# Will this change to a Trainium2 kernel pass its check?

The kernel runs 3 model parts in a row (w2v, aftf, olmo1) on the 8 cores of one Trainium2 chip. It is written with Tile and Bass and kept as a source tree under src/, which a build step joins into one file. The check builds it, runs it in the instruction-level simulator with the race detector on, and compares the outputs with a reference. The source before the change passes.

## The change

~~~diff
--- a/src/aftf/mix.py
+++ b/src/aftf/mix.py
@@ -10,13 +10,13 @@
     for k in range(8):
         step = nc.tensor.matmul(ps, lhsT=a[w][:, k, :], rhs=x[:, k], start=k == 0 and bias_row is None, stop=k == 7)
     return ps, s.pe.tick(step)
-def flip(K, s, bank, src, dst, ready):
-    nc, ps = K.nc, K.A.half(bank)
+def flip(K, s, ps, src, dst, ready):
+    nc = K.nc
     s.pe.wait(ready)
     for r in range(4):
         step = nc.tensor.transpose(ps[:, 128 * r : 128 * r + 128], src[:, 128 * r : 128 * r + 128], K.A["ident"][:, :])
     s.dve.wait(s.pe.tick(step))
-    return s.dve.tick(nc.vector.tensor_copy(dst[:, :, :], ps[:, 0:512].rearrange("p (r f) -> p r f", r=4)))
+    return s.dve.tick(nc.vector.tensor_copy(dst[:, :, :], ps.rearrange("p (r f) -> p r f", r=4)))
 def weigh(K, s, bank, src, ready):
     nc = K.nc
     s.pe.wait(ready)
@@ -37,15 +37,15 @@
         v, full = project(K, s, 1, "wv2")
         s.dve.wait(full, heavy)
         both = s.dve.tick(nc.vector.scalar_tensor_tensor(out=hvT[:, :], in0=v, scalar=vec[:, BV : BV + 1], in1=heT[:, :], op0=ALU.add, op1=ALU.mult))
-        he = flip(K, s, 4, heT, heN, heavy)
+        he = flip(K, s, a.half(3)[:, 0:512], heT, heN, heavy)
         q, full = project(K, s, 2, "wq2")
         s.act.wait(full)
         gate = s.act.tick(nc.scalar.activation(out=sig[:, :], in_=q, func=ACTF.Sigmoid, bias=vec[:, BQ : BQ + 1], scale=1.0))
-        hv = flip(K, s, 5, hvT, hvN, both)
-        s.dve.wait(weigh(K, s, 6, heN, he))
-        part = s.dve.tick(nc.vector.reciprocal(rden[:, :], a.bank(6)))
-        s.dve.wait(weigh(K, s, 7, hvN, hv), part)
-        part = s.dve.tick(nc.vector.tensor_tensor(out=rden[:, :], in0=rden[:, :], in1=a.bank(7), op=ALU.mult))
+        hv = flip(K, s, a.half(3)[:, 512:1024], hvT, hvN, both)
+        s.dve.wait(weigh(K, s, 4, heN, he))
+        part = s.dve.tick(nc.vector.reciprocal(rden[:, :], a.bank(4)))
+        s.dve.wait(weigh(K, s, 5, hvN, hv), part)
+        part = s.dve.tick(nc.vector.tensor_tensor(out=rden[:, :], in0=rden[:, :], in1=a.bank(5), op=ALU.mult))
         s.dve.wait(part, gate)
         dst = a["mix2_s"][:, :, :].rearrange("p s (h i) -> p h s i", h=2)
         for h in range(2):
@@ -53,6 +53,6 @@
             step = nc.vector.tensor_tensor(out=dst[:, h], in0=two(rden), in1=two(sig), op=ALU.mult)
         s.dve.tick(step)
         s.last(s.pe, a["x1_d"], a["wk2"], a["wv2"], a["wq2"], a["bkrow"], a["ones"], a["ident"], a["nearT"])
-        s.last(s.dve, heT, hvT, sig, heN, hvN, rden, a["mix2_s"], vec, m, *a.pair)
+        s.last(s.dve, heT, hvT, sig, heN, hvN, rden, a["mix2_s"], vec, m, *a.pair[0:3])
         s.last(s.act, heT, sig, vec, m, a.pair[1])
 
--- a/src/aftf/near.py
+++ b/src/aftf/near.py
@@ -13,7 +13,7 @@
             s.pool.wait(ready)
             masked.append(s.pool.tick(nc.gpsimd.affine_select(out=diag, in_=diag, pattern=[[-1, 128]], compare_op=ALU.is_ge, fill=0.0, base=0, channel_multiplier=1)))
         for r in range(4):
-            ps = a.half(6 + r % 2)
+            ps = a.half(4 + r % 2)
             s.pe.wait(*masked, *emptied[r - 2 : r - 1])
             for t in range(r, 4):
                 step = nc.tensor.transpose(ps[:, 128 * t : 128 * t + 128], pos[:, t, 128 * r : 128 * r + 128], a["ident"][:, :])
@@ -21,5 +21,5 @@
             emptied.append(s.dve.tick(nc.vector.tensor_copy(nearT[:, r, 128 * r : 512], ps[:, 128 * r : 512])))
         s.last(s.pe, pos, a["ident"])
         s.last(s.act, m)
-        s.last(s.dve, nearT, a.pair[3])
+        s.last(s.dve, nearT, a.pair[2])
 
--- a/src/common/mlp.py
+++ b/src/common/mlp.py
@@ -3,41 +3,56 @@
 def chunks(T):
     n = 8 if 8 * T <= 512 else 4
     return [(r, n) for r in range(0, 8, n)]
-def up(K, p, tiles=range(4)):
-    nc, a = K.nc, K.A
-    h, w, hid, T = a[p.hd], a[p.wup], a[p.hid], p.T
-    steps = [(j, r0, nr) for j in tiles for r0, nr in chunks(T)]
-    used = a.pair[0 : (min(len(steps), 4) + 1) // 2]
-    with section(K, "up_" + p.hid) as s:
-        gelus = []
-        for i, (j, r0, nr) in enumerate(steps):
-            ps = a.bank(i % 4)[:, 0 : nr * T]
-            s.pe.wait(*gelus[i - 4 : i - 3])
+class Banks:
+    def __init__(self, K, s):
+        self.K, self.s, self.i, self.emptied = K, s, 0, []
+    def take(self, n):
+        self.s.pe.wait(*self.emptied[-2:-1] if self.i > 1 else ())
+        self.i += 1
+        return self.K.A.bank(6 + (self.i - 1) % 2)[:, 0:n]
+    def give(self, mark):
+        self.emptied.append(mark)
+        return mark
+def up(K, s, p, banks, tiles):
+    nc, a, T = K.nc, K.A, p.T
+    h, w, hid = a[p.hd], a[p.wup], a[p.hid]
+    for j in tiles:
+        for r0, nr in chunks(T):
+            ps = banks.take(nr * T)
             for k in range(8):
                 cols = h[:, r0 : r0 + nr, T * k : T * k + T]
                 mm = nc.tensor.matmul(ps, lhsT=w[:, k, 128 * j : 128 * j + 128], rhs=cols, start=k == 0, stop=k == 7)
             s.act.wait(s.pe.tick(mm))
-            b = a[p.vec][:, p.bup + j : p.bup + j + 1]
-            gelus.append(s.act.tick(nc.scalar.activation(out=hid[:, j, r0 * T : r0 * T + nr * T], in_=ps, func=ACTF.Gelu_apprx_tanh, bias=b)))
-        s.last(s.pe, h, w)
-        s.last(s.act, hid, a[p.vec], *used)
-def down(K, p, tiles=range(8)):
-    nc, a = K.nc, K.A
-    w, hid, out, T = a[p.wdn], a[p.hid], a[p.ps], p.T
-    steps = [(j, r0, nr) for j in tiles for r0, nr in chunks(T)]
-    used = a.pair[2 : 2 + (min(len(steps), 4) + 1) // 2]
-    with section(K, "down_" + p.hid) as s:
-        emptied = []
-        for i, (j, r0, nr) in enumerate(steps):
-            ps = a.bank(4 + i % 4)[:, 0 : nr * T]
-            s.pe.wait(*emptied[i - 4 : i - 3])
+            b, out = a[p.vec][:, p.bup + j : p.bup + j + 1], hid[:, j, r0 * T : r0 * T + nr * T]
+            banks.give(s.act.tick(nc.scalar.activation(out=out, in_=ps, func=ACTF.Gelu_apprx_tanh, bias=b)))
+            yield
+def down(K, s, p, banks, tiles):
+    nc, a, T = K.nc, K.A, p.T
+    w, hid, out = a[p.wdn], a[p.hid], a[p.ps]
+    s.pe.wait(*banks.emptied[-1:])
+    for j in tiles:
+        for r0, nr in chunks(T):
+            ps = banks.take(nr * T)
             for k in range(4):
                 mm = nc.tensor.matmul(ps, lhsT=w[:, k, 128 * j : 128 * j + 128], rhs=hid[:, k, r0 * T : r0 * T + nr * T], start=k == 0, stop=k == 3)
-            e, copy = ((s.dve, nc.vector.tensor_copy), (s.act, nc.scalar.copy))[i % 2]
+            e, copy = ((s.dve, nc.vector.tensor_copy), (s.act, nc.scalar.copy))[banks.i % 2]
             e.wait(s.pe.tick(mm))
-            dst, src = out[:, r0 : r0 + nr, T * j : T * j + T], ps.rearrange("p (s t) -> p s t", t=T)
-            emptied.append(e.tick(copy(dst, src)))
-        s.last(s.pe, w, hid)
-        for e in (s.dve, s.act):
-            s.last(e, out, *used)
+            banks.give(e.tick(copy(out[:, r0 : r0 + nr, T * j : T * j + T], ps.rearrange("p (s t) -> p s t", t=T))))
+            yield
+def run(K, p, ups=(), downs=(), beside=None, loads=()):
+    a = K.A
+    with section(K, f"mlp_{p.hid}_{len(ups)}{len(downs)}") as s:
+        banks, other = Banks(K, s), beside and beside(K, s)
+        for n, steps in ((2, up(K, s, p, banks, ups)), (1, down(K, s, p, banks, downs))):
+            for i, _ in enumerate(steps):
+                if banks.i == 1:
+                    K.stream.put(K, s, loads, (s.pe, 1))
+                for _ in range(n if other else 0):
+                    other.step()
+        if other:
+            other.close()
+        s.last(s.pe, *([a[p.hd], a[p.wup]] if ups else []), *([a[p.wdn]] if downs else []), a[p.hid])
+        s.last(s.act, a[p.hid], *([a[p.vec]] if ups else []), a.pair[3], *([a[p.ps]] if downs else []))
+        if downs:
+            s.last(s.dve, a[p.ps], a.pair[3])
 
--- a/src/common/section.py
+++ b/src/common/section.py
@@ -16,7 +16,8 @@
                 self.engine.wait_ge(clock.sem, n)
 class Section:
     def __init__(self, nc, sems, done):
-        self.done, self.at_end = done, []
+        self.done, self.at_end, self.loads = done, [], {}
+        self.sp = Clock(nc.sync, None)
         self.clocks = [Clock(getattr(nc, e), s) for e, s in zip(ENGINES, sems)]
         self.pe, self.act, self.dve, self.pool = self.clocks
     def free(self, mark, *tensors):
--- a/src/common/stream.py
+++ b/src/common/stream.py
@@ -1,20 +1,23 @@
-from src.common.section import whole
+from src.common.section import section, whole
 RING = 4
 class Stream:
     def __init__(self, tc):
         self.ring = [tc.alloc_semaphore(f"load{i}") for i in range(RING)]
         self.turn = 0
+    def put(self, K, s, loads, *marks):
+        s.sp.wait(*marks)
+        for tensor, dst, src in loads:
+            sem = self.ring[self.turn % RING]
+            n = s.loads.get(sem.num, 0)
+            if self.turn >= RING:
+                K.nc.sync.wait_ge(sem, n)
+            s.loads[sem.num] = n + 16
+            K.nc.sync.dma_start(out=dst, in_=src).then_inc(sem, 16)
+            s.done.setdefault((sem, n + 16), []).append(whole(tensor))
+            self.turn += 1
     def issue(self, K, name, loads):
-        done, count = {}, [0] * RING
-        with K.tc.tile_critical(name="load_" + name, done=done):
-            for tensor, dst, src in loads:
-                i = self.turn % RING
-                if self.turn >= RING:
-                    K.nc.sync.wait_ge(self.ring[i], count[i])
-                count[i] += 16
-                K.nc.sync.dma_start(out=dst, in_=src).then_inc(self.ring[i], 16)
-                done.setdefault((self.ring[i], count[i]), []).append(whole(tensor))
-                self.turn += 1
+        with section(K, "load_" + name) as s:
+            self.put(K, s, loads)
 def folded(K, name, src, k=8):
     t = K.A[name]
     return t, whole(t), K.ins[src][:, :].rearrange("(p k) n -> p k n", k=k)
--- a/src/olmo1/plan.py
+++ b/src/olmo1/plan.py
@@ -3,8 +3,8 @@
 GATE_AT = (0, 46, 86, 70)
 DOWN_AT = (26, 34, 181, 143)
 PLAN = {
-    **{f"gate{i}": (GATE_AT[i] * KB, (128, 2, 8, 256), BF16, (6, 6, 12, 13)[i], 16) for i in range(4)},
-    **{f"upw{i}": (GATE_AT[i] * KB + 8 * KB, (128, 2, 8, 256), BF16, (6, 6, 12, 13)[i], 16) for i in range(4)},
+    **{f"gate{i}": (GATE_AT[i] * KB, (128, 2, 8, 256), BF16, (8, 9, 12, 13)[i], 16) for i in range(4)},
+    **{f"upw{i}": (GATE_AT[i] * KB + 8 * KB, (128, 2, 8, 256), BF16, (8, 9, 12, 13)[i], 16) for i in range(4)},
     **{f"dn{i}": (DOWN_AT[i] * KB, (128, 8, 2, 256), BF16, (15, 15, 14, 14)[i], 17) for i in range(4)},
     "z3_s": (67 * KB, (128, 16, 32), BF16, 15, 16),
     "z3_d": (135 * KB, (128, 8, 512), BF16, 15, 16),
--- a/src/schedule.py
+++ b/src/schedule.py
@@ -26,58 +26,52 @@
     load_(K, "first", load.first(K))
     load.vectors(K)
     consts.make(K)
-    load_(K, "second", load.second(K) + aftf_load.early(K))
-    load.biases(K)
-    aftf_load.vectors(K)
-    olmo1_load.vectors(K)
     with exchange.round_of(K, 8, "h0_d0", "h0_d1", "mixA_d", "mixB_d", "hA_d", "hB_d", "pA_d", "x1_d"):
+        w2v_enter.run(K, 0)
+        load.cast(K)
         for b in range(2):
-            w2v_enter.run(K, b)
             project.columns(K, w2v_enter.COLUMNS[b])
-            exchange.gather(K, a[f"h0_d{b}"][:, :, :], a[f"h0_s{b}"][:, :, :].rearrange("p k t -> p (k t)"))
+            gather_rows(K, f"h0_d{b}", f"h0_s{b}")
+            if b == 0:
+                w2v_enter.run(K, 1)
+        qkv.run(K, 0)
+        qkv.run(K, 1, load.second(K) + aftf_load.early(K))
+        load.biases(K)
         load.residual(K)
-        qkv.run(K, 0)
-        qkv.run(K, 1)
         attend.run(K, w2v.A, (0, 1))
-        exchange.scatter(K, a["mixA_d"][:, :, :], a["mixA_s"][:, :, :])
-        attend.run(K, w2v.B, (0,))
+        scatter(K, "mixA_d", "mixA_s")
+        aftf_load.vectors(K)
+        olmo1_load.vectors(K)
         aftf_load.biases(K)
         project.run(K, A)
         project.columns(K, A)
-        exchange.gather(K, a["hA_d"][:, :, :], a["hA_s"][:, :, :].rearrange("p k t -> p (k t)"))
-        attend.run(K, w2v.B, (1,))
-        exchange.scatter(K, a["mixB_d"][:, :, :], a["mixB_s"][:, :, :])
-        mlp.up(K, A)
-        load_(K, "olmo1_0", olmo1_load.gate_up(K, 0) + olmo1_load.gate_up(K, 1))
-        mlp.down(K, A)
-        exchange.scatter(K, a["pA_d"][:, :, :], a["pA_s"][:, :, :])
+        gather_rows(K, "hA_d", "hA_s")
+        mlp.run(K, A, range(4), range(8), beside=lambda K, s: attend.Attend(K, s, w2v.B, (0, 1)))
+        scatter(K, "pA_d", "pA_s")
+        scatter(K, "mixB_d", "mixB_s")
+        near.run(K)
         project.run(K, B)
+        finish.run(K, A)
+        load_(K, "aftf_late", aftf_load.late(K) + olmo1_load.gate_up(K, 0))
+        enter.run(K, a["yA"])
         project.columns(K, B)
-        exchange.gather(K, a["hB_d"][:, :, :], a["hB_s"][:, :, :].rearrange("p k t -> p (k t)"))
-        near.run(K)
-        load_(K, "aftf_late", aftf_load.late(K))
-        finish.run(K, A)
-        enter.run(K, a["yA"])
-        mlp.up(K, B, (0, 1))
+        gather_rows(K, "hB_d", "hB_s")
         project.columns(K, aftf_groups.ENTER)
-        exchange.gather(K, a["x1_d"][:, :, :], a["x1_s"][:, :, :].rearrange("p k t -> p (k t)"))
-    mlp.up(K, B, (2, 3))
+        gather_rows(K, "x1_d", "x1_s")
+    mlp.run(K, B, range(4), loads=olmo1_load.gate_up(K, 1))
     with exchange.round_of(K, 5, "y0_root", "mix2_d", "h2_d", "p2_d", "pB_d"):
+        mix.run(K)
+        scatter(K, "mix2_d", "mix2_s")
         stores.send_stripes(K, a["y0_root"], w2v.A.stripes, a["yA"])
-        mlp.down(K, B, (0, 1))
-        mix.run(K)
-        exchange.scatter(K, a["mix2_d"][:, :, :], a["mix2_s"][:, :, :])
-        mlp.down(K, B, (2, 3, 4))
+        mlp.run(K, B, downs=(0, 1, 2, 3, 4))
         project.run(K, C)
-        mlp.down(K, B, (5, 6))
+        mlp.run(K, B, downs=(5, 6))
         project.columns(K, C)
-        exchange.gather(K, a["h2_d"][:, :, :], a["h2_s"][:, :, :].rearrange("p k t -> p (k t)"))
-        mlp.down(K, B, (7,))
-        exchange.scatter(K, a["pB_d"][:, :, :], a["pB_s"][:, :, :])
-        load_(K, "olmo1_2", olmo1_load.gate_up(K, 2) + olmo1_load.gate_up(K, 3))
-        mlp.up(K, C)
-        mlp.down(K, C)
-        exchange.scatter(K, a["p2_d"][:, :, :], a["p2_s"][:, :, :])
+        gather_rows(K, "h2_d", "h2_s")
+        mlp.run(K, B, downs=(7,))
+        scatter(K, "pB_d", "pB_s")
+        mlp.run(K, C, range(4), range(8), loads=olmo1_load.gate_up(K, 2) + olmo1_load.gate_up(K, 3))
+        scatter(K, "p2_d", "p2_s")
     with exchange.round_of(K, 3, "y0_root", "y1_root", "z3_d"):
         finish.run(K, B)
         load_(K, "olmo1_4", olmo1_load.down(K, 0) + olmo1_load.down(K, 1) + olmo1_load.down(K, 2) + olmo1_load.down(K, 3))
@@ -89,7 +83,7 @@
         stores.send_stripes(K, a["y1_root"], ((0, 1), (256, 1)), a["y2"])
     down.selector(K)
     with exchange.round_of(K, 6, "res3", "hid3_d0", "hid3_d1", "hid3_d2", "hid3_d3", "y2_root"):
-        exchange.scatter(K, a["res3"][:, :, :], a["y2c"][:, :, :])
+        scatter(K, "res3", "y2c")
         for q in range(4):
             gateup.quarter(K, q)
             exchange.gather(K, a[f"hid3_d{q}"][:, :, :], a[f"hid3_s{q}"][:, :, :].rearrange("p j t -> p (j t)"))
@@ -98,4 +92,8 @@
         down.run(K)
         stores.send_columns(K, a["y2_root"], a["y3"])
     stores.store(K, 2, a["y2_root"])
+def gather_rows(K, dst, src):
+    exchange.gather(K, K.A[dst][:, :, :], K.A[src][:, :, :].rearrange("p k t -> p (k t)"))
+def scatter(K, dst, src):
+    exchange.scatter(K, K.A[dst][:, :, :], K.A[src][:, :, :])
 
--- a/src/w2v/attend.py
+++ b/src/w2v/attend.py
@@ -10,25 +10,32 @@
         stop = min(end, (q // 256 + 1) * 256)
         yield q - g.spans[b][0], q // 256, q % 256 // 32, (stop - q) // 32
         q = stop
-def run(K, g, blocks):
-    a, todo = K.A, [u for b in blocks for u in units(g, b)]
-    n = len(todo)
-    ends = {sum(u[0] <= b for u in todo): b for b in blocks}
-    with section(K, f"attend{g.name}{blocks[0]}") as s:
-        exps, scaled, flipped, copied = [], [], [], []
-        for i in range(n + 5):
-            if i < n:
-                exps.append(weigh(K, s, g, todo[i], i, exps[i - 2 : i - 1], flipped[i - 4 : i - 3]))
-            if 0 <= i - 1 < n:
-                scaled.append(scale(K, s, i - 1, exps[i - 1]))
-            if 0 <= i - 3 < n:
-                flipped.append(flip(K, s, i - 3, scaled[i - 3], copied[i - 5 : i - 4]))
-            if 0 <= i - 4 < n:
-                copied.append(copy(K, s, todo[i - 4], i - 4, flipped[i - 4]))
-            if i - 4 in ends:
-                mix(K, s, g, ends[i - 4], copied[i - 6 : i - 4])
+class Attend:
+    def __init__(self, K, s, g, blocks):
+        self.K, self.s, self.g, self.blocks, self.i = K, s, g, blocks, 0
+        self.todo = [u for b in blocks for u in units(g, b)]
+        self.ends = {sum(u[0] <= b for u in self.todo): b for b in blocks}
+        self.exps, self.scaled, self.flipped, self.copied, self.mixed = [], [], [], [], []
+    def step(self):
+        K, s, g, i, n, copied = self.K, self.s, self.g, self.i, len(self.todo), self.copied
+        if i < n:
+            self.exps.append(weigh(K, s, g, self.todo[i], i, self.exps[i - 2 : i - 1], self.flipped[i - 4 : i - 3]))
+        if 0 <= i - 1 < n:
+            self.scaled.append(scale(K, s, i - 1, self.exps[i - 1]))
+        if 0 <= i - 3 < n:
+            self.flipped.append(flip(K, s, i - 3, self.scaled[i - 3], copied[i - 4 : i - 3]))
+        if 0 <= i - 4 < n:
+            copied.append(copy(K, s, self.todo[i - 4], i - 4, self.flipped[i - 4]))
+        if i - 4 in self.ends:
+            self.mixed.append(mix(K, s, g, self.ends[i - 4], copied[i - 6 : i - 4], self.mixed[-1:]))
+        self.i += 1
+        return self.i < n + 5
+    def close(self):
+        while self.step():
+            pass
+        s, g, a, blocks = self.s, self.g, self.K.A, self.blocks
         s.last(s.pe, a["q" + g.name], a["kT"], a["v"], a["ident"], *(a[f"p{i}"] for i in range(4)), *(a[f"pT{2 * b + e}"] for b in blocks for e in range(2)))
-        s.last(s.dve, a[f"mix{g.name}_s"], a["att1"], a.pair[2], a.pair[3])
+        s.last(s.dve, a[f"mix{g.name}_s"], a["att1"], a.pair[2])
         s.last(s.act, a.pair[0], a.pair[1], a.pair[2])
 def weigh(K, s, g, unit, i, pair_free, p_free):
     nc, a = K.nc, K.A
@@ -52,7 +59,7 @@
     s.dve.wait(s.dve.tick(nc.vector.reciprocal(st[:, 2:3], st[:, 1:2])))
     return s.dve.tick(nc.vector.tensor_scalar(out=p[:, :], in0=p[:, :], scalar1=st[:, 2:3], scalar2=None, op0=ALU.mult))
 def flip(K, s, i, ready, bank_free):
-    nc, p, ps = K.nc, K.A[f"p{i % 4}"], K.A.half(4 + i % 2)
+    nc, p, ps = K.nc, K.A[f"p{i % 4}"], K.A.half(4)
     s.pe.wait(ready, *bank_free)
     for r in range(5):
         step = nc.tensor.transpose(ps[:, 128 * r : 128 * r + 128], p[:, 128 * r : 128 * r + 128], K.A["ident"][:, :])
@@ -60,17 +67,17 @@
 def copy(K, s, unit, i, ready):
     nc, a = K.nc, K.A
     b, e, _, c = unit
-    cols = a.half(4 + i % 2)[:, 0:640].rearrange("p (r t) -> p r t", r=5)
+    cols = a.half(4)[:, 0:640].rearrange("p (r t) -> p r t", r=5)
     clock, put = (s.dve, nc.vector.tensor_copy) if i % 4 == 3 else (s.act, nc.scalar.copy)
     clock.wait(ready)
     if e is None:
         put(a[f"pT{2 * b}"][:, :, c : c + 64], cols[:, :, 0:64])
         return clock.tick(put(a[f"pT{2 * b + 1}"][:, :, c : c + 64], cols[:, :, 64:128]))
     return clock.tick(put(a[f"pT{2 * b + e}"][:, :, c : c + 128], cols))
-def mix(K, s, g, b, ready):
+def mix(K, s, g, b, ready, bank_free):
     nc, a, n = K.nc, K.A, g.spans[b][1]
-    out = a.pair[3][:, b, 0:n]
-    s.pe.wait(*ready)
+    out = a.bank(5)[:, 0:n]
+    s.pe.wait(*ready, *bank_free)
     for r in range(5):
         for e in range(2):
             rows = slice(64 * e, 64 * e + 64)
@@ -80,5 +87,8 @@
         dst = a[f"mix{g.name}_s"][:, s0 : s0 + ns, 32 * h : 32 * h + 32]
         src = out[:, c : c + 32 * ns].rearrange("p (s i) -> p s i", i=32)
         step = nc.vector.tensor_copy(dst, src)
-    s.dve.tick(step)
+    return s.dve.tick(step)
+def run(K, g, blocks):
+    with section(K, f"attend{g.name}{blocks[0]}") as s:
+        Attend(K, s, g, blocks).close()
 
--- a/src/w2v/groups.py
+++ b/src/w2v/groups.py
@@ -7,5 +7,5 @@
         T=g.mine, mix=f"mix{n}_d", w="wo1", x="x" + n, z="zg", h=f"h{n}_s", scratch="stg1", row="AB".index(n), vec="vec1", gain=GM, bias=BM, eps=EPS,
         after="bd1", bank=bank, hd=f"h{n}_d", wup="wup1", hid="hid" + n, bup=BUP, wdn="wdn1", ps=f"p{n}_s", pd=f"p{n}_d", y="y" + n, all=f"y{n}_all",
     )
-GROUP = {"A": names(A, 0), "B": names(B, 4)}
+GROUP = {"A": names(A, 0), "B": names(B, 0)}
 
--- a/src/w2v/load.py
+++ b/src/w2v/load.py
@@ -22,7 +22,8 @@
     for name, c, n in (("g_a", GA, 8), ("b_a", BA, 8), ("b_q", BQ, 1), ("b_k", BK, 1), ("b_v", BV, 1), ("g_m", GM, 8), ("b_m", BM, 8)):
         nc.scalar.dma_start(out=s[:, c : c + n], in_=i["w2v_" + name][:].rearrange("(p k) -> p k", k=n))
     nc.scalar.dma_start(out=s[:, BUP : BUP + 4], in_=i["w2v_b_up"][:].rearrange("(j p) -> p j", p=128), allow_slow_non_contiguous=True)
-    nc.gpsimd.tensor_copy(K.A["vec1"][:, 0:39], s[:, 0:39])
+def cast(K):
+    K.nc.gpsimd.tensor_copy(K.A["vec1"][:, 0:39], K.A["vec1_b"][:, 0:39])
 def biases(K):
     nc, i, a = K.nc, K.ins, K.A
     nc.scalar.dma_start(out=a["bo1"][:, :], in_=i["w2v_b_o"][:].unsqueeze(0).broadcast_to([96, 1024]))
--- a/src/w2v/plan.py
+++ b/src/w2v/plan.py
@@ -8,15 +8,15 @@
     "wk1": (123 * KB, (128, 8, 128), BF16, 0, 1),
     "wv1": (125 * KB, (128, 8, 128), BF16, 0, 1),
     "vT": (190 * KB, (128, 640), BF16, 1, 1),
-    "qA": (46 * KB, (128, 512), BF16, 1, 5),
-    "qB": (47 * KB, (128, 768), BF16, 1, 5),
-    "kT": (48 * KB + 512, (128, 1280), BF16, 1, 5),
-    "v": (51 * KB, (128, 10, 128), BF16, 1, 5),
-    "p0": (54 * KB, (128, 640), BF16, 2, 5),
-    "p1": (54 * KB + 1280, (128, 640), BF16, 2, 5),
-    "p2": (54 * KB + 2560, (128, 640), BF16, 2, 5),
-    "p3": (54 * KB + 3840, (128, 640), BF16, 2, 5),
-    **{f"pT{i}": ((164, 181)[i // 2] * KB + 4480 * (i % 2), (128, 5, 448), BF16, 2, 5) for i in range(4)},
+    "qA": (46 * KB, (128, 512), BF16, 1, 6),
+    "qB": (47 * KB, (128, 768), BF16, 1, 6),
+    "kT": (48 * KB + 512, (128, 1280), BF16, 1, 6),
+    "v": (51 * KB, (128, 10, 128), BF16, 1, 6),
+    "p0": (54 * KB, (128, 640), BF16, 2, 6),
+    "p1": (54 * KB + 1280, (128, 640), BF16, 2, 6),
+    "p2": (54 * KB + 2560, (128, 640), BF16, 2, 6),
+    "p3": (54 * KB + 3840, (128, 640), BF16, 2, 6),
+    **{f"pT{i}": ((0, 181)[i // 2] * KB + 4480 * (i % 2), (128, 5, 448), BF16, 2, 6) for i in range(4)},
     "wo1": (70 * KB, (128, 8, 1024), BF16, 0, 7),
     "wup1": (86 * KB, (128, 8, 512), BF16, 0, 9),
     "wdn1": (94 * KB, (128, 4, 1024), BF16, 0, 11),
@@ -46,7 +46,7 @@
     "bd1": (68 * KB, (96, 1024), BF16, 0, 13),
     "st1": (62 * KB + 512, (128, 2, 16), F32, 0, 1),
     "stg1": (197 * KB + 768, (128, 2, 16), F32, 4, 13),
-    "att1": (63 * KB, (128, 20, 4), F32, 2, 5),
+    "att1": (63 * KB, (128, 20, 4), F32, 2, 6),
     "zg": (64 * KB, (96, 1024), BF16, 4, 7),
 }
 
--- a/src/w2v/qkv.py
+++ b/src/w2v/qkv.py
@@ -4,11 +4,12 @@
 from src.w2v.load import BK, BQ, BV
 def parts(h, k):
     return h[:, :, 80 * k : 80 * k + 64], h[:, :, 80 * k + 64 : 80 * k + 80]
-def run(K, b):
+def run(K, b, loads=()):
     nc, a = K.nc, K.A
     h, vec, kT, v = a[f"h0_d{b}"], a["vec1"], a["kT"], a["v"]
     with section(K, f"qkv{b}") as s:
         vT = biased(K, s, a["vT"], 0, a.pair[0], BV, s.pe.tick(columns(K, a.pair[0], "wv1", h)))
+        K.stream.put(K, s, loads, vT)
         biased(K, s, kT, BLOCK * b, a.pair[1], BK, s.pe.tick(columns(K, a.pair[1], "wk1", h)))
         queries(K, s, b, s.pe.tick(columns(K, a.pair[2], "wq1", h)))
         s.pe.wait(vT)
~~~

## Review

The diff moves PSUM use (half(3), half(4), bank(6), pair[0:3]) and plan lifetimes such as pT0 and the gate and upw entries. Where does src/ define pair, half and bank, and which lines use them?

~~~text
$ grep -rnE '\bpair\b|half\(|bank\(|PLAN|def (last|free|tick|wait|section)' src
src/olmo1/down.py:13:        out = [a.bank(4 + 2 * i)[:, 0:256] for i in range(2)]
src/olmo1/down.py:26:        s.last(s.dve, y, a.pair[2], a.pair[3])
src/olmo1/gateup.py:9:            ps, sg = a.pair[(2 * q + j) % 4], a[f"sg{j}"]
src/olmo1/gateup.py:20:            s.free(done, a.pair[(2 * q + j) % 4], sg)
src/olmo1/plan.py:5:PLAN = {
src/olmo1/enter.py:16:    z, z3, vec, ps = a["zg2"], a["z3_s"], a["vec3"], a.half(2)
src/olmo1/enter.py:31:        s.free((s.dve, 1), z3, a.pair[1])
src/schedule.py:16:PLAN = {**consts.PLAN, **w2v_plan.PLAN, **aftf_plan.PLAN, **olmo1_plan.PLAN}
src/schedule.py:20:        K = Kernel(tc, ins, outs, arena.Arena(nc, slab, PLAN))
src/common/section.py:8:    def tick(self, step):
src/common/section.py:12:    def wait(self, *marks):
src/common/section.py:22:    def free(self, mark, *tensors):
src/common/section.py:24:    def last(self, clock, *tensors):
src/common/section.py:33:def section(K, name):
src/common/arena.py:22:        self.pair = [nc.alloc_psum_tensor(f"pair{i}", [128, 2, 512], F32) for i in range(PAIRS)]
src/common/arena.py:25:    def bank(self, i):
src/common/arena.py:26:        return self.pair[i // 2][:, i % 2, :]
src/common/arena.py:27:    def half(self, i):
src/common/arena.py:28:        return self.pair[i // 2][:, i % 2, :].bitcast(BF16)
src/common/mlp.py:10:    used = a.pair[0 : (min(len(steps), 4) + 1) // 2]
src/common/mlp.py:14:            ps = a.bank(i % 4)[:, 0 : nr * T]
src/common/mlp.py:28:    used = a.pair[2 : 2 + (min(len(steps), 4) + 1) // 2]
src/common/mlp.py:32:            ps = a.bank(4 + i % 4)[:, 0 : nr * T]
src/common/project.py:10:            ps, cols = a.bank(p.bank + half), slice(512 * half, 512 * half + 512)
src/common/project.py:22:        s.last(s.dve, z, a.pair[p.bank // 2])
src/common/project.py:26:    z, h, vec, ps = a[p.z], a[p.h], a[p.vec], a.half(p.bank + 2)
src/common/project.py:37:        s.last(s.dve, h, vec, a.pair[p.bank // 2 + 1])
src/common/consts.py:3:PLAN = {
src/common/finish.py:8:            ps, cols = a.bank(p.bank + half), slice(512 * half, 512 * half + 512)
src/common/finish.py:16:        s.last(s.dve, x, y, a.pair[p.bank // 2])
src/aftf/mix.py:7:    ps = a.bank(bank)
src/aftf/mix.py:14:    nc, ps = K.nc, K.A.half(bank)
src/aftf/mix.py:25:        step = nc.tensor.matmul(K.A.bank(bank)[:, cols], lhsT=src[:, r, :], rhs=K.A["nearT"][:, r, cols], start=r == 0, stop=r == 3, skip_group_check=True)
src/aftf/mix.py:46:        part = s.dve.tick(nc.vector.reciprocal(rden[:, :], a.bank(6)))
src/aftf/mix.py:48:        part = s.dve.tick(nc.vector.tensor_tensor(out=rden[:, :], in0=rden[:, :], in1=a.bank(7), op=ALU.mult))
src/aftf/mix.py:56:        s.last(s.dve, heT, hvT, sig, heN, hvN, rden, a["mix2_s"], vec, m, *a.pair)
src/aftf/mix.py:57:        s.last(s.act, heT, sig, vec, m, a.pair[1])
src/aftf/near.py:16:            ps = a.half(6 + r % 2)
src/aftf/near.py:24:        s.last(s.dve, nearT, a.pair[3])
src/aftf/plan.py:3:PLAN = {
(54 lines in all)
~~~

The grep showed pair and half set in src/common/arena.py (lines 22 to 28) and clocks in src/common/section.py. How large is each bank, and do half(4) and half(3) share memory with bank(4) and bank(3)?

~~~text
$ cat -n src/common/arena.py | sed -n '1,60p'
1	from src.common.types import BF16, F32
2	SIZE = 205 * 1024
3	PAIRS = 4
4	def width(shape, dtype):
5	    n = 4 if dtype == F32 else 2
6	    for d in shape[1:]:
7	        n *= d
8	    return n
9	def check(plan):
10	    rows = [(o, o + width(s, t), a, b, n) for n, (o, s, t, a, b) in plan.items()]
11	    for i, (lo, hi, a, b, n) in enumerate(rows):
12	        assert hi <= SIZE and lo % 32 == 0, f"{n} ends at {hi}"
13	        for lo2, hi2, a2, b2, n2 in rows[:i]:
14	            assert hi <= lo2 or hi2 <= lo or b < a2 or b2 < a, f"{n} and {n2} share bytes in stages {max(a, a2)}..{min(b, b2)}"
15	class Arena:
16	    def __init__(self, nc, slab, plan):
17	        check(plan)
18	        base = nc.lookup_mloc(slab).addr
19	        self.t = {n: nc.alloc_sbuf_tensor_at(n, list(s), t, offset=base + o) for n, (o, s, t, _, _) in plan.items()}
20	        for name, shape in (("y0_root", [1280, 1024]), ("y1_root", [512, 1024]), ("y2_root", [256, 2048])):
21	            self.t[name] = nc.dram_tensor(name, shape, BF16)
22	        self.pair = [nc.alloc_psum_tensor(f"pair{i}", [128, 2, 512], F32) for i in range(PAIRS)]
23	    def __getitem__(self, name):
24	        return self.t[name]
25	    def bank(self, i):
26	        return self.pair[i // 2][:, i % 2, :]
27	    def half(self, i):
28	        return self.pair[i // 2][:, i % 2, :].bitcast(BF16)
~~~

Each bank is one of two 512-float rows of a pair; half(i) is a bitcast view of the same row as bank(i), so they share bytes. How do marks, tick and last in src/common/section.py order readers and writers inside a section?

~~~text
$ cat -n src/common/section.py | sed -n '1,60p'
1	from contextlib import contextmanager
2	ENGINES = ("tensor", "scalar", "vector", "gpsimd")
3	def whole(t):
4	    return t[tuple(slice(None) for _ in t.shape)]
5	class Clock:
6	    def __init__(self, engine, sem):
7	        self.engine, self.sem, self.n, self.seen = engine, sem, 0, {}
8	    def tick(self, step):
9	        step.then_inc(self.sem, 1)
10	        self.n += 1
11	        return self, self.n
12	    def wait(self, *marks):
13	        for clock, n in marks:
14	            if self.seen.get(clock, 0) < n:
15	                self.seen[clock] = n
16	                self.engine.wait_ge(clock.sem, n)
17	class Section:
18	    def __init__(self, nc, sems, done):
19	        self.done, self.at_end = done, []
20	        self.clocks = [Clock(getattr(nc, e), s) for e, s in zip(ENGINES, sems)]
21	        self.pe, self.act, self.dve, self.pool = self.clocks
22	    def free(self, mark, *tensors):
23	        self.done.setdefault((mark[0].sem, mark[1]), []).extend(map(whole, tensors))
24	    def last(self, clock, *tensors):
25	        self.at_end.append((clock, tensors))
26	    def close(self):
27	        for clock, tensors in self.at_end:
28	            self.free((clock, clock.n), *tensors)
29	        for c in self.clocks:
30	            if c.n:
31	                self.done.setdefault((c.sem, c.n), [])
32	@contextmanager
33	def section(K, name):
34	    done = {}
35	    with K.nc.named_scope(name), K.tc.tile_critical(name=name, done=done):
36	        s = Section(K.nc, K.sems, done)
37	        yield s
38	        s.close()
~~~

The arena lines showed half(4) is the row of bank(4), and the diff gives every attention unit's transposes that row. In src/w2v/attend.py, before the change, what order did weigh, flip and copy hold, and which marks did each wait on?

~~~text
$ cat -n src/w2v/attend.py | sed -n '1,80p'
1	from src.common.section import section
2	from src.common.types import ACTF, ALU, AX
3	from src.w2v.config import BLOCK
4	def units(g, b):
5	    q0, n = g.spans[b]
6	    return [(b, e, q0 + 128 * i, 128 * i) for i in range(n // 128) for e in range(2)] + [(b, None, q0 + n - 64, n - 64)]
7	def pieces(g, b):
8	    q, end = g.spans[b][0], sum(g.spans[b])
9	    while q < end:
10	        stop = min(end, (q // 256 + 1) * 256)
11	        yield q - g.spans[b][0], q // 256, q % 256 // 32, (stop - q) // 32
12	        q = stop
13	def run(K, g, blocks):
14	    a, todo = K.A, [u for b in blocks for u in units(g, b)]
15	    n = len(todo)
16	    ends = {sum(u[0] <= b for u in todo): b for b in blocks}
17	    with section(K, f"attend{g.name}{blocks[0]}") as s:
18	        exps, scaled, flipped, copied = [], [], [], []
19	        for i in range(n + 5):
20	            if i < n:
21	                exps.append(weigh(K, s, g, todo[i], i, exps[i - 2 : i - 1], flipped[i - 4 : i - 3]))
22	            if 0 <= i - 1 < n:
23	                scaled.append(scale(K, s, i - 1, exps[i - 1]))
24	            if 0 <= i - 3 < n:
25	                flipped.append(flip(K, s, i - 3, scaled[i - 3], copied[i - 5 : i - 4]))
26	            if 0 <= i - 4 < n:
27	                copied.append(copy(K, s, todo[i - 4], i - 4, flipped[i - 4]))
28	            if i - 4 in ends:
29	                mix(K, s, g, ends[i - 4], copied[i - 6 : i - 4])
30	        s.last(s.pe, a["q" + g.name], a["kT"], a["v"], a["ident"], *(a[f"p{i}"] for i in range(4)), *(a[f"pT{2 * b + e}"] for b in blocks for e in range(2)))
31	        s.last(s.dve, a[f"mix{g.name}_s"], a["att1"], a.pair[2], a.pair[3])
32	        s.last(s.act, a.pair[0], a.pair[1], a.pair[2])
33	def weigh(K, s, g, unit, i, pair_free, p_free):
34	    nc, a = K.nc, K.A
35	    b, e, q0, _ = unit
36	    q, kT, ps, p, st = a["q" + g.name], a["kT"], a.pair[i % 2], a[f"p{i % 4}"], a["att1"][:, i, :]
37	    s.pe.wait(*pair_free)
38	    for half in range(2):
39	        c = BLOCK * b + 320 * half
40	        for e1 in (0, 1) if e is None else (e,):
41	            rows = slice(64 * e1, 64 * e1 + 64)
42	            out, cols = (ps[rows, half, 0:320], slice(q0, q0 + 64)) if e is None else (ps[:, half, 0:320], slice(q0, q0 + 128))
43	            step = nc.tensor.matmul(out, lhsT=q[rows, cols], rhs=kT[rows, c : c + 320], start=True, stop=True)
44	    s.dve.wait(s.pe.tick(step))
45	    top = s.dve.tick(nc.vector.tensor_reduce(out=st[:, 0:1], in_=ps[:, :, 0:320], axis=AX.XY, op=ALU.max, negate=True))
46	    s.act.wait(top, *p_free)
47	    out = p[:, :].rearrange("p (h c) -> p h c", h=2)
48	    return s.act.tick(nc.scalar.activation(out=out, in_=ps[:, :, 0:320], func=ACTF.Exp, bias=st[:, 0:1], scale=1.0, accum_out=st[:, 1:2]))
49	def scale(K, s, i, ready):
50	    nc, p, st = K.nc, K.A[f"p{i % 4}"], K.A["att1"][:, i, :]
51	    s.dve.wait(ready)
52	    s.dve.wait(s.dve.tick(nc.vector.reciprocal(st[:, 2:3], st[:, 1:2])))
53	    return s.dve.tick(nc.vector.tensor_scalar(out=p[:, :], in0=p[:, :], scalar1=st[:, 2:3], scalar2=None, op0=ALU.mult))
54	def flip(K, s, i, ready, bank_free):
55	    nc, p, ps = K.nc, K.A[f"p{i % 4}"], K.A.half(4 + i % 2)
56	    s.pe.wait(ready, *bank_free)
57	    for r in range(5):
58	        step = nc.tensor.transpose(ps[:, 128 * r : 128 * r + 128], p[:, 128 * r : 128 * r + 128], K.A["ident"][:, :])
59	    return s.pe.tick(step)
60	def copy(K, s, unit, i, ready):
61	    nc, a = K.nc, K.A
62	    b, e, _, c = unit
63	    cols = a.half(4 + i % 2)[:, 0:640].rearrange("p (r t) -> p r t", r=5)
64	    clock, put = (s.dve, nc.vector.tensor_copy) if i % 4 == 3 else (s.act, nc.scalar.copy)
65	    clock.wait(ready)
66	    if e is None:
67	        put(a[f"pT{2 * b}"][:, :, c : c + 64], cols[:, :, 0:64])
68	        return clock.tick(put(a[f"pT{2 * b + 1}"][:, :, c : c + 64], cols[:, :, 64:128]))
69	    return clock.tick(put(a[f"pT{2 * b + e}"][:, :, c : c + 128], cols))
70	def mix(K, s, g, b, ready):
71	    nc, a, n = K.nc, K.A, g.spans[b][1]
72	    out = a.pair[3][:, b, 0:n]
73	    s.pe.wait(*ready)
74	    for r in range(5):
75	        for e in range(2):
76	            rows = slice(64 * e, 64 * e + 64)
77	            step = nc.tensor.matmul(out[rows, :], lhsT=a["v"][:, 5 * b + r, rows], rhs=a[f"pT{2 * b + e}"][:, r, 0:n], start=r == 0, stop=r == 4)
78	    s.dve.wait(s.pe.tick(step))
79	    for c, h, s0, ns in pieces(g, b):
80	        dst = a[f"mix{g.name}_s"][:, s0 : s0 + ns, 32 * h : 32 * h + 32]
~~~

The lines put flip before copy in one step, so copied[i-4:i-3] looks empty when flip reads it: hazard one. Hazard two: Stream.put waits on sync even with no loads. Hazard three: one mix bank shared by flips. How does tile_critical close and clear semaphores?

~~~text
$ grep -rnE 'tile_critical|def .*critical|critical_exit|sem_clear|semaphore_clear|clear_sem' lib/concourse
(library or docs, not printed)
~~~

The grep pointed to lib/concourse/tile_rust.pyi line 849 for the tile_critical definition. Does its description say how semaphores are reset?

~~~text
$ cat -n lib/concourse/tile_rust.pyi | sed -n '847,926p'
(library or docs, not printed)
~~~

Those stub lines gave the signature with done and no account of resets. Which pages of docs/ say how a section with done ends and when its semaphores are cleared?

~~~text
$ grep -rnE 'done=|tile_critical.*(semaphore|clear|reset|exit|done)|same bank|PSUM bank' docs
(library or docs, not printed)
~~~

The grep pointed to docs/trainium-docs/programming-models/02-tile.md lines 135 to 171 for sections with done, and to memories/02-psum.md line 183 for bank collisions. Does a sync wait that no done entry covers count as a fault there?

~~~text
$ cat -n docs/trainium-docs/programming-models/02-tile.md | sed -n '116,180p'
(library or docs, not printed)
~~~

For sections with done=, 02-tile.md says that Tile puts no waits between a body's own instructions and keeps counting listed semaphores until the context closes; an idle sync wait thus likely meets no clear. The pT0 hunk moves to offset 0: who else lies there, and in which stages?

~~~text
$ cat -n src/w2v/plan.py | sed -n '1,52p'
1	from src.common.types import BF16, F32
2	KB = 1024
3	PLAN = {
4	    **{f"xe{b}": ((155 + 2 * b) * KB, (80, 1024), BF16, 0, 0) for b in range(2)},
5	    **{f"h0_s{b}": (159 * KB + 1280 * b, (128, 8, 80), BF16, 0, 1) for b in range(2)},
6	    **{f"h0_d{b}": (10 * KB * b, (128, 8, 640), BF16, 0, 1) for b in range(2)},
7	    "wq1": (121 * KB, (128, 8, 128), BF16, 0, 1),
8	    "wk1": (123 * KB, (128, 8, 128), BF16, 0, 1),
9	    "wv1": (125 * KB, (128, 8, 128), BF16, 0, 1),
10	    "vT": (190 * KB, (128, 640), BF16, 1, 1),
11	    "qA": (46 * KB, (128, 512), BF16, 1, 5),
12	    "qB": (47 * KB, (128, 768), BF16, 1, 5),
13	    "kT": (48 * KB + 512, (128, 1280), BF16, 1, 5),
14	    "v": (51 * KB, (128, 10, 128), BF16, 1, 5),
15	    "p0": (54 * KB, (128, 640), BF16, 2, 5),
16	    "p1": (54 * KB + 1280, (128, 640), BF16, 2, 5),
17	    "p2": (54 * KB + 2560, (128, 640), BF16, 2, 5),
18	    "p3": (54 * KB + 3840, (128, 640), BF16, 2, 5),
19	    **{f"pT{i}": ((164, 181)[i // 2] * KB + 4480 * (i % 2), (128, 5, 448), BF16, 2, 5) for i in range(4)},
20	    "wo1": (70 * KB, (128, 8, 1024), BF16, 0, 7),
21	    "wup1": (86 * KB, (128, 8, 512), BF16, 0, 9),
22	    "wdn1": (94 * KB, (128, 4, 1024), BF16, 0, 11),
23	    "xA": (102 * KB, (64, 1024), F32, 0, 8),
24	    "xB": (106 * KB, (96, 1024), F32, 0, 13),
25	    "xAb": (110 * KB, (64, 1024), BF16, 0, 1),
26	    "xBb": (112 * KB, (96, 1024), BF16, 0, 1),
27	    "mixA_s": (114 * KB, (128, 8, 64), BF16, 2, 4),
28	    "mixA_d": (115 * KB, (128, 8, 64), BF16, 0, 4),
29	    "mixB_s": (116 * KB, (128, 8, 96), BF16, 3, 7),
30	    "mixB_d": (117 * KB + 512, (128, 8, 96), BF16, 0, 7),
31	    "hA_s": (121 * KB, (128, 8, 64), BF16, 4, 6),
32	    "hB_s": (122 * KB, (128, 8, 96), BF16, 7, 9),
33	    "hA_d": (127 * KB, (128, 8, 512), BF16, 0, 6),
34	    "hB_d": (143 * KB, (128, 8, 768), BF16, 0, 9),
35	    "hidA": (155 * KB, (128, 4, 512), BF16, 6, 6),
36	    "hidB": (159 * KB, (128, 4, 768), BF16, 9, 11),
37	    "pA_s": (165 * KB, (128, 8, 512), BF16, 6, 8),
38	    "pA_d": (173 * KB, (128, 8, 512), BF16, 0, 8),
39	    "pB_s": (181 * KB, (128, 8, 768), BF16, 11, 13),
40	    "pB_d": (143 * KB, (128, 8, 768), BF16, 11, 13),
41	    "yA": (193 * KB, (64, 1024), BF16, 8, 10),
42	    "yB": (195 * KB, (96, 1024), BF16, 13, 14),
43	    "vec1_b": (199 * KB, (128, 40), BF16, 0, 0),
44	    "vec1": (197 * KB, (128, 40), F32, 0, 13),
45	    "bo1": (66 * KB, (96, 1024), BF16, 0, 1),
46	    "bd1": (68 * KB, (96, 1024), BF16, 0, 13),
47	    "st1": (62 * KB + 512, (128, 2, 16), F32, 0, 1),
48	    "stg1": (197 * KB + 768, (128, 2, 16), F32, 4, 13),
49	    "att1": (63 * KB, (128, 20, 4), F32, 2, 5),
50	    "zg": (64 * KB, (96, 1024), BF16, 4, 7),
51	}
~~~

The grep in docs/ had also pointed to memories/02-psum.md line 183 on two engines in one bank, which bears on mix.py's two flips sharing bank 3 and on half(4). What does that page say of such an access?

~~~text
$ cat -n docs/trainium-docs/memories/02-psum.md | sed -n '181,215p'
(library or docs, not printed)
~~~

The plan ends h0_d at stage 1 and starts pT at stage 2, so those w2v entries do not clash at offset 0; aftf entries there were not read. The PSUM page says the detector flags accesses by two engines to one bank and partition quadrant if nothing orders them, on any bytes. In src/aftf/mix.py, do any PE waits order the hvT flip behind the heN copy?

~~~text
$ cat -n src/aftf/mix.py | sed -n '1,58p'
1	from src.aftf.config import BQ, BV
2	from src.common.section import section
3	from src.common.types import ACTF, ALU, AX
4	def project(K, s, bank, w, bias_row=None):
5	    nc, a = K.nc, K.A
6	    x = a["x1_d"][:, :, :].rearrange("p r (k h i) -> p k h r i", k=8, h=2)
7	    ps = a.bank(bank)
8	    if bias_row is not None:
9	        nc.tensor.matmul(ps, lhsT=bias_row, rhs=a["ones"][:, :], start=True, stop=False)
10	    for k in range(8):
11	        step = nc.tensor.matmul(ps, lhsT=a[w][:, k, :], rhs=x[:, k], start=k == 0 and bias_row is None, stop=k == 7)
12	    return ps, s.pe.tick(step)
13	def flip(K, s, bank, src, dst, ready):
14	    nc, ps = K.nc, K.A.half(bank)
15	    s.pe.wait(ready)
16	    for r in range(4):
17	        step = nc.tensor.transpose(ps[:, 128 * r : 128 * r + 128], src[:, 128 * r : 128 * r + 128], K.A["ident"][:, :])
18	    s.dve.wait(s.pe.tick(step))
19	    return s.dve.tick(nc.vector.tensor_copy(dst[:, :, :], ps[:, 0:512].rearrange("p (r f) -> p r f", r=4)))
20	def weigh(K, s, bank, src, ready):
21	    nc = K.nc
22	    s.pe.wait(ready)
23	    for r in range(4):
24	        cols = slice(128 * r, 512)
25	        step = nc.tensor.matmul(K.A.bank(bank)[:, cols], lhsT=src[:, r, :], rhs=K.A["nearT"][:, r, cols], start=r == 0, stop=r == 3, skip_group_check=True)
26	    return s.pe.tick(step)
27	def run(K):
28	    nc, a = K.nc, K.A
29	    vec, m = a["vec2"], a["negmax"]
30	    heT, hvT, sig, heN, hvN, rden = (a[n] for n in ("heT", "hvT", "sig", "heN", "hvN", "rden"))
31	    with section(K, "mix") as s:
32	        k, full = project(K, s, 0, "wk2", a["bkrow"][:, :])
33	        s.dve.wait(full)
34	        top = s.dve.tick(nc.vector.tensor_reduce(out=m[:, 4:5], in_=k, axis=AX.X, op=ALU.max, negate=True))
35	        s.act.wait(top)
36	        heavy = s.act.tick(nc.scalar.activation(out=heT[:, :], in_=k, func=ACTF.Exp, bias=m[:, 4:5], scale=1.0))
37	        v, full = project(K, s, 1, "wv2")
38	        s.dve.wait(full, heavy)
39	        both = s.dve.tick(nc.vector.scalar_tensor_tensor(out=hvT[:, :], in0=v, scalar=vec[:, BV : BV + 1], in1=heT[:, :], op0=ALU.add, op1=ALU.mult))
40	        he = flip(K, s, 4, heT, heN, heavy)
41	        q, full = project(K, s, 2, "wq2")
42	        s.act.wait(full)
43	        gate = s.act.tick(nc.scalar.activation(out=sig[:, :], in_=q, func=ACTF.Sigmoid, bias=vec[:, BQ : BQ + 1], scale=1.0))
44	        hv = flip(K, s, 5, hvT, hvN, both)
45	        s.dve.wait(weigh(K, s, 6, heN, he))
46	        part = s.dve.tick(nc.vector.reciprocal(rden[:, :], a.bank(6)))
47	        s.dve.wait(weigh(K, s, 7, hvN, hv), part)
48	        part = s.dve.tick(nc.vector.tensor_tensor(out=rden[:, :], in0=rden[:, :], in1=a.bank(7), op=ALU.mult))
49	        s.dve.wait(part, gate)
50	        dst = a["mix2_s"][:, :, :].rearrange("p s (h i) -> p h s i", h=2)
51	        for h in range(2):
52	            two = lambda t: t[:, 256 * h : 256 * h + 256].rearrange("p (s i) -> p s i", i=32)
53	            step = nc.vector.tensor_tensor(out=dst[:, h], in0=two(rden), in1=two(sig), op=ALU.mult)
54	        s.dve.tick(step)
55	        s.last(s.pe, a["x1_d"], a["wk2"], a["wv2"], a["wq2"], a["bkrow"], a["ones"], a["ident"], a["nearT"])
56	        s.last(s.dve, heT, hvT, sig, heN, hvN, rden, a["mix2_s"], vec, m, *a.pair)
57	        s.last(s.act, heT, sig, vec, m, a.pair[1])
~~~

The old mix.py lines show the PE wait of the hvT flip is on both, made before the heN copy, and the he mark enters only weigh afterwards: a bank-3 conflict. In the stage table of src/aftf/plan.py, do any entries lie on 0 to 8960 or 46 KB to 64 KB through stage 6, which arena.check would refuse?

~~~text
$ cat -n src/aftf/plan.py | sed -n '1,60p'
1	from src.common.types import BF16, F32
2	KB = 1024
3	PLAN = {
4	    "pos": (42 * KB, (128, 4, 512), BF16, 0, 9),
5	    "nearT": (16 * KB, (128, 4, 512), BF16, 6, 10),
6	    "wq2": (22 * KB, (128, 8, 128), BF16, 0, 10),
7	    "wk2": (24 * KB, (128, 8, 128), BF16, 0, 10),
8	    "wv2": (20 * KB, (128, 8, 128), BF16, 0, 10),
9	    "wup2": (26 * KB, (128, 8, 512), BF16, 0, 14),
10	    "wdn2": (34 * KB, (128, 4, 1024), BF16, 0, 14),
11	    "wo2": (70 * KB, (128, 8, 1024), BF16, 8, 12),
12	    "x1_s": (123 * KB + 512, (128, 8, 64), BF16, 8, 10),
13	    "x1_d": (135 * KB, (128, 8, 512), BF16, 0, 10),
14	    "heT": (62 * KB, (128, 512), BF16, 10, 10),
15	    "hvT": (63 * KB, (128, 512), BF16, 10, 10),
16	    "sig": (64 * KB, (128, 512), BF16, 10, 10),
17	    "heN": (65 * KB, (128, 4, 128), BF16, 10, 10),
18	    "hvN": (66 * KB, (128, 4, 128), BF16, 10, 10),
19	    "rden": (114 * KB, (128, 512), F32, 10, 10),
20	    "mix2_s": (119 * KB, (128, 8, 64), BF16, 10, 12),
21	    "mix2_d": (120 * KB, (128, 8, 64), BF16, 10, 12),
22	    "xC": (110 * KB, (64, 1024), F32, 8, 15),
23	    "zg2": (116 * KB, (64, 1024), BF16, 8, 15),
24	    "h2_s": (124 * KB + 512, (128, 8, 64), BF16, 12, 14),
25	    "h2_d": (127 * KB, (128, 8, 512), BF16, 12, 14),
26	    "hid2": (155 * KB, (128, 4, 512), BF16, 14, 14),
27	    "p2_s": (165 * KB, (128, 8, 512), BF16, 14, 15),
28	    "p2_d": (173 * KB, (128, 8, 512), BF16, 14, 15),
29	    "y2": (193 * KB, (64, 1024), BF16, 15, 17),
30	    "bo2": (199 * KB, (64, 1024), BF16, 5, 8),
31	    "bd2": (201 * KB, (64, 1024), BF16, 5, 15),
32	    "vec2": (197 * KB + 160, (128, 40), F32, 0, 15),
33	    "vec2_b": (198 * KB, (128, 40), BF16, 0, 5),
34	    "stg2": (197 * KB + 512, (128, 3, 16), F32, 4, 15),
35	    "negmax": (198 * KB + 512, (128, 8), F32, 5, 10),
36	    "bkrow": (198 * KB + 128, (1, 128), BF16, 0, 10),
37	}
~~~

In the aftf plan the lowest entry is nearT at 16 KB, and none of its entries lies on 46 KB to 64 KB before stage 10. Open: consts and olmo1 entries outside the diff, and a cycle in the new schedule order. Does the check report the unordered PSUM accesses found in attend.py and mix.py?

## Verdict

1. The change gives all attention flips half(4); before, flips alternated half(4) and half(5). arena.py 25-28 makes half(i) the row of bank(i).
2. Old attend.py line 25 waited on copied[i-5:i-4], the copy of the unit two earlier, already recorded. The new slice copied[i-4:i-3] names the previous unit's copy, but step still calls flip before copy. At that moment copied holds i-4 marks, so the slice is empty.
3. The PE wait is then on scaled[i-3] alone. weigh, ahead of it in the step, waits on exps and flipped marks of earlier steps, never on that copy, so transposes can overwrite 0:640 while ACT or DVE has not read it. The copy waits on flipped[i-4], not on this flip. Per 02-tile.md, Tile puts no waits between the instructions of a tile_critical body.
4. mix.py puts both flips in bank 3. The hvT flip waits on both (line 39), ticked before the heN copy of line 19; he reaches PE in weigh, afterwards. Columns differ, but 02-psum.md line 206 says the detector reports accesses by two engines to one bank and quadrant if nothing orders them, on any bytes. Before, banks 4 and 5 separated them.
5. Memory: pT0 and pT1 at 0 to 8960 follow h0_d (stage 1) and precede gate0 (stage 8); aftf has nothing there. Consts entries are unread.
6. Idle sync waits in Stream.put likely meet no clear: with done=, listed semaphores count on until the context closes.
7. A build cycle from the new order was not read and stays open, weighed less likely. The races weigh most.

Forecast: data race.

## The check

~~~text
tile_stack_w2v_aftf_olmo1.py: 35 modules, 1009 lines
E   concourse.bass_interp.WorkerRaceCondition: Worker process crashed during simulation: 1 (exit code 1), 2 (exit code 1), 3 (exit code 1), 4 (exit code 1), 5 (exit code 1), 6 (exit code 1), 7 (exit code 1), 8 (exit code 1)
E   Worker 1 raised bass_rust.PsumBankConflict: PSUM bank conflict (core 0): Activation READ(pair2) and the earlier PE WRITE(pair2) both use PSUM bank 4, partitions 0-31, and nothing orders them: the earlier instruction is PE instruction #155 and engine Activation is only synchronized with PE instructions through #139. Two engines may not access one 2048-byte PSUM bank within the same 32-partition quadrant at the same time, reads included and whether or not their bytes overlap (here partitions 0-127 on PE and 0-127 on Activation): the bank is one single-ported RAM per partition and the hardware does not arbitrate. On trn2 the NEFF runs to completion and NRT reports TRAINIUM_NC_ERROR_TYPE_PSUM_COLLISION (NRT_EXEC_COMPLETED_WITH_ERR, code 1004), a colliding read can return corrupted data and a colliding Activation or DVE write is mostly dropped; measured for every pairing of a PE write, an Activation read or write and a DVE read or write in one block, clean across quadrants and across banks. Order the two with a semaphore wait, or put them on different banks. (neuron-cc's scheduler fen
E   Prior Instruction I-633 :  PE Matmult out=[dt.bfloat16@pair2_set+128:[[2048, 128], [1, 128]]] in=[dt.bfloat16@timed_kernel/ident_94_set:[[128, 128], [1, 128]], dt.bfloat16@timed_kernel/p3_115_set+128:[[640, 128], [1, 128]]] start_tensor_calc=True stop_tensor_calc=True is_transpose=True tile_size=(128, 128) tile_position=(0, 0)  layer=timed_kernel/attendA0
E   Current Instruction I-599 : ACT TensorCopy wait:S[DMAHOSTGEN0_88]>=16 out=[dt.bfloat16@timed_kernel/pT0_116_set:[[2240, 128], [448, 5], [1, 128]]] in=[dt.bfloat16@pair2_set:[[2048, 128], [1, 640]]]  update:S[steps_scalar]++1 layer=timed_kernel/attendA0
E   Prior WRITE AP: PhysicalAccessPattern(ap=[[2048, 128], [1, 128]], offset=128, dtype=dt.bfloat16, dynamic_ap_info=None, memref='pair2', memsetref='pair2_set', shape_register=None, bass_ap=None)
E   Current READ AP: PhysicalAccessPattern(ap=[[2048, 128], [1, 640]], offset=0, dtype=dt.bfloat16, dynamic_ap_info=None, memref='pair2', memsetref='pair2_set', shape_register=None, bass_ap=None)
E   Prior Instruction Traceback:
E     File "test_sim_stack_w2v_aftf_olmo1.py", line 1161, in test_tile_stack_w2v_aftf_olmo1
E       _rtest()
E     File "test_sim_stack_w2v_aftf_olmo1.py", line 867, in test_tile_stack_w2v_aftf_olmo1
E       _ret = tile_stack_w2v_aftf_olmo1_kernel(tc, ins, outs)
E     File "src/main.py:6, in tile_stack_w2v_aftf_olmo1_kernel
E       schedule__run(tc, ins, outs)
E     File "src/schedule.py:22, in schedule__run
E       schedule__stages(K)
E     File "src/schedule.py:41, in schedule__stages
E       w2v_attend__run(K, w2v_config__A, (0, 1))
E     File "src/w2v/attend.py:93, in w2v_attend__run
E       w2v_attend__Attend(K, s, g, blocks).close()
E     File "src/w2v/attend.py:34, in close
E       while self.step():
E     File "src/w2v/attend.py:26, in step
E       self.flipped.append(w2v_attend__flip(K, s, i - 3, self.scaled[i - 3], copied[i - 4 : i - 3]))
E     File "src/w2v/attend.py:65, in w2v_attend__flip
E       step = nc.tensor.transpose(ps[:, 128 * r : 128 * r + 128], p[:, 128 * r : 128 * r + 128], K.A["ident"][:, :])
E   Current Instruction Traceback:
E     File "test_sim_stack_w2v_aftf_olmo1.py", line 1161, in test_tile_stack_w2v_aftf_olmo1
E       _rtest()
E     File "test_sim_stack_w2v_aftf_olmo1.py", line 867, in test_tile_stack_w2v_aftf_olmo1
E       _ret = tile_stack_w2v_aftf_olmo1_kernel(tc, ins, outs)
E     File "src/main.py:6, in tile_stack_w2v_aftf_olmo1_kernel
E       schedule__run(tc, ins, outs)
E     File "src/schedule.py:22, in schedule__run
E       schedule__stages(K)
E     File "src/schedule.py:41, in schedule__stages
E       w2v_attend__run(K, w2v_config__A, (0, 1))
E     File "src/w2v/attend.py:93, in w2v_attend__run
E       w2v_attend__Attend(K, s, g, blocks).close()
E     File "src/w2v/attend.py:34, in close
E       while self.step():
...
E       copied.append(w2v_attend__copy(K, s, self.todo[i - 4], i - 4, self.flipped[i - 4]))
E     File "src/w2v/attend.py:76, in w2v_attend__copy
E       return clock.tick(put(a[f"pT{2 * b + e}"][:, :, c : c + 128], cols))
E   (The other workers' errors are in this exception's `raised`, and on stderr.)
1 failed
~~~

## Finding the cause

The run answered: PsumBankConflict on bank 4 in attendA0, an ACT copy read against a PE transpose write, the write traced to src/w2v/attend.py line 26. Which lines of step in the changed src/w2v/attend.py set flip before copy, and is copied still without the needed mark?

~~~text
$ cat -n src/w2v/attend.py | sed -n '13,92p'
13	class Attend:
14	    def __init__(self, K, s, g, blocks):
15	        self.K, self.s, self.g, self.blocks, self.i = K, s, g, blocks, 0
16	        self.todo = [u for b in blocks for u in units(g, b)]
17	        self.ends = {sum(u[0] <= b for u in self.todo): b for b in blocks}
18	        self.exps, self.scaled, self.flipped, self.copied, self.mixed = [], [], [], [], []
19	    def step(self):
20	        K, s, g, i, n, copied = self.K, self.s, self.g, self.i, len(self.todo), self.copied
21	        if i < n:
22	            self.exps.append(weigh(K, s, g, self.todo[i], i, self.exps[i - 2 : i - 1], self.flipped[i - 4 : i - 3]))
23	        if 0 <= i - 1 < n:
24	            self.scaled.append(scale(K, s, i - 1, self.exps[i - 1]))
25	        if 0 <= i - 3 < n:
26	            self.flipped.append(flip(K, s, i - 3, self.scaled[i - 3], copied[i - 4 : i - 3]))
27	        if 0 <= i - 4 < n:
28	            copied.append(copy(K, s, self.todo[i - 4], i - 4, self.flipped[i - 4]))
29	        if i - 4 in self.ends:
30	            self.mixed.append(mix(K, s, g, self.ends[i - 4], copied[i - 6 : i - 4], self.mixed[-1:]))
31	        self.i += 1
32	        return self.i < n + 5
33	    def close(self):
34	        while self.step():
35	            pass
36	        s, g, a, blocks = self.s, self.g, self.K.A, self.blocks
37	        s.last(s.pe, a["q" + g.name], a["kT"], a["v"], a["ident"], *(a[f"p{i}"] for i in range(4)), *(a[f"pT{2 * b + e}"] for b in blocks for e in range(2)))
38	        s.last(s.dve, a[f"mix{g.name}_s"], a["att1"], a.pair[2])
39	        s.last(s.act, a.pair[0], a.pair[1], a.pair[2])
40	def weigh(K, s, g, unit, i, pair_free, p_free):
41	    nc, a = K.nc, K.A
42	    b, e, q0, _ = unit
43	    q, kT, ps, p, st = a["q" + g.name], a["kT"], a.pair[i % 2], a[f"p{i % 4}"], a["att1"][:, i, :]
44	    s.pe.wait(*pair_free)
45	    for half in range(2):
46	        c = BLOCK * b + 320 * half
47	        for e1 in (0, 1) if e is None else (e,):
48	            rows = slice(64 * e1, 64 * e1 + 64)
49	            out, cols = (ps[rows, half, 0:320], slice(q0, q0 + 64)) if e is None else (ps[:, half, 0:320], slice(q0, q0 + 128))
50	            step = nc.tensor.matmul(out, lhsT=q[rows, cols], rhs=kT[rows, c : c + 320], start=True, stop=True)
51	    s.dve.wait(s.pe.tick(step))
52	    top = s.dve.tick(nc.vector.tensor_reduce(out=st[:, 0:1], in_=ps[:, :, 0:320], axis=AX.XY, op=ALU.max, negate=True))
53	    s.act.wait(top, *p_free)
54	    out = p[:, :].rearrange("p (h c) -> p h c", h=2)
55	    return s.act.tick(nc.scalar.activation(out=out, in_=ps[:, :, 0:320], func=ACTF.Exp, bias=st[:, 0:1], scale=1.0, accum_out=st[:, 1:2]))
56	def scale(K, s, i, ready):
57	    nc, p, st = K.nc, K.A[f"p{i % 4}"], K.A["att1"][:, i, :]
58	    s.dve.wait(ready)
59	    s.dve.wait(s.dve.tick(nc.vector.reciprocal(st[:, 2:3], st[:, 1:2])))
60	    return s.dve.tick(nc.vector.tensor_scalar(out=p[:, :], in0=p[:, :], scalar1=st[:, 2:3], scalar2=None, op0=ALU.mult))
61	def flip(K, s, i, ready, bank_free):
62	    nc, p, ps = K.nc, K.A[f"p{i % 4}"], K.A.half(4)
63	    s.pe.wait(ready, *bank_free)
64	    for r in range(5):
65	        step = nc.tensor.transpose(ps[:, 128 * r : 128 * r + 128], p[:, 128 * r : 128 * r + 128], K.A["ident"][:, :])
66	    return s.pe.tick(step)
67	def copy(K, s, unit, i, ready):
68	    nc, a = K.nc, K.A
69	    b, e, _, c = unit
70	    cols = a.half(4)[:, 0:640].rearrange("p (r t) -> p r t", r=5)
71	    clock, put = (s.dve, nc.vector.tensor_copy) if i % 4 == 3 else (s.act, nc.scalar.copy)
72	    clock.wait(ready)
73	    if e is None:
74	        put(a[f"pT{2 * b}"][:, :, c : c + 64], cols[:, :, 0:64])
75	        return clock.tick(put(a[f"pT{2 * b + 1}"][:, :, c : c + 64], cols[:, :, 64:128]))
76	    return clock.tick(put(a[f"pT{2 * b + e}"][:, :, c : c + 128], cols))
77	def mix(K, s, g, b, ready, bank_free):
78	    nc, a, n = K.nc, K.A, g.spans[b][1]
79	    out = a.bank(5)[:, 0:n]
80	    s.pe.wait(*ready, *bank_free)
81	    for r in range(5):
82	        for e in range(2):
83	            rows = slice(64 * e, 64 * e + 64)
84	            step = nc.tensor.matmul(out[rows, :], lhsT=a["v"][:, 5 * b + r, rows], rhs=a[f"pT{2 * b + e}"][:, r, 0:n], start=r == 0, stop=r == 4)
85	    s.dve.wait(s.pe.tick(step))
86	    for c, h, s0, ns in pieces(g, b):
87	        dst = a[f"mix{g.name}_s"][:, s0 : s0 + ns, 32 * h : 32 * h + 32]
88	        src = out[:, c : c + 32 * ns].rearrange("p (s i) -> p s i", i=32)
89	        step = nc.vector.tensor_copy(dst, src)
90	    return s.dve.tick(step)
91	def run(K, g, blocks):
92	    with section(K, f"attend{g.name}{blocks[0]}") as s:
~~~

The verdict also gave src/aftf/mix.py as a second place where two flips share a bank; do the changed lines there still give the hvT flip no mark of the heN copy?

~~~text
$ cat -n src/aftf/mix.py | sed -n '13,58p'
13	def flip(K, s, ps, src, dst, ready):
14	    nc = K.nc
15	    s.pe.wait(ready)
16	    for r in range(4):
17	        step = nc.tensor.transpose(ps[:, 128 * r : 128 * r + 128], src[:, 128 * r : 128 * r + 128], K.A["ident"][:, :])
18	    s.dve.wait(s.pe.tick(step))
19	    return s.dve.tick(nc.vector.tensor_copy(dst[:, :, :], ps.rearrange("p (r f) -> p r f", r=4)))
20	def weigh(K, s, bank, src, ready):
21	    nc = K.nc
22	    s.pe.wait(ready)
23	    for r in range(4):
24	        cols = slice(128 * r, 512)
25	        step = nc.tensor.matmul(K.A.bank(bank)[:, cols], lhsT=src[:, r, :], rhs=K.A["nearT"][:, r, cols], start=r == 0, stop=r == 3, skip_group_check=True)
26	    return s.pe.tick(step)
27	def run(K):
28	    nc, a = K.nc, K.A
29	    vec, m = a["vec2"], a["negmax"]
30	    heT, hvT, sig, heN, hvN, rden = (a[n] for n in ("heT", "hvT", "sig", "heN", "hvN", "rden"))
31	    with section(K, "mix") as s:
32	        k, full = project(K, s, 0, "wk2", a["bkrow"][:, :])
33	        s.dve.wait(full)
34	        top = s.dve.tick(nc.vector.tensor_reduce(out=m[:, 4:5], in_=k, axis=AX.X, op=ALU.max, negate=True))
35	        s.act.wait(top)
36	        heavy = s.act.tick(nc.scalar.activation(out=heT[:, :], in_=k, func=ACTF.Exp, bias=m[:, 4:5], scale=1.0))
37	        v, full = project(K, s, 1, "wv2")
38	        s.dve.wait(full, heavy)
39	        both = s.dve.tick(nc.vector.scalar_tensor_tensor(out=hvT[:, :], in0=v, scalar=vec[:, BV : BV + 1], in1=heT[:, :], op0=ALU.add, op1=ALU.mult))
40	        he = flip(K, s, a.half(3)[:, 0:512], heT, heN, heavy)
41	        q, full = project(K, s, 2, "wq2")
42	        s.act.wait(full)
43	        gate = s.act.tick(nc.scalar.activation(out=sig[:, :], in_=q, func=ACTF.Sigmoid, bias=vec[:, BQ : BQ + 1], scale=1.0))
44	        hv = flip(K, s, a.half(3)[:, 512:1024], hvT, hvN, both)
45	        s.dve.wait(weigh(K, s, 4, heN, he))
46	        part = s.dve.tick(nc.vector.reciprocal(rden[:, :], a.bank(4)))
47	        s.dve.wait(weigh(K, s, 5, hvN, hv), part)
48	        part = s.dve.tick(nc.vector.tensor_tensor(out=rden[:, :], in0=rden[:, :], in1=a.bank(5), op=ALU.mult))
49	        s.dve.wait(part, gate)
50	        dst = a["mix2_s"][:, :, :].rearrange("p s (h i) -> p h s i", h=2)
51	        for h in range(2):
52	            two = lambda t: t[:, 256 * h : 256 * h + 256].rearrange("p (s i) -> p s i", i=32)
53	            step = nc.vector.tensor_tensor(out=dst[:, h], in0=two(rden), in1=two(sig), op=ALU.mult)
54	        s.dve.tick(step)
55	        s.last(s.pe, a["x1_d"], a["wk2"], a["wv2"], a["wq2"], a["bkrow"], a["ones"], a["ident"], a["nearT"])
56	        s.last(s.dve, heT, hvT, sig, heN, hvN, rden, a["mix2_s"], vec, m, *a.pair[0:3])
57	        s.last(s.act, heT, sig, vec, m, a.pair[1])
~~~

The lines showed both: attend.py calls flip (line 26) before copy (line 28), and mix.py line 44 still passes both, not he. The patch moves copy ahead of flip and gives the hvT flip the he mark. Does the check then report any further conflict?

PsumBankConflict names PSUM bank 4 in attendA0: an Activation copy (read of pair2) and a PE transpose reading p3 (write), with Activation synchronized with PE through #139 but the write at #155. The change set flip and copy (attend.py lines 62 and 70) both to half(4), so unit i-3 must wait on the copy of unit i-4. Line 26 passes copied[i-4:i-3], but line 28 appends that mark afterwards; copied then holds i-4 marks, the slice is empty, and PE waits on scaled[i-3] alone. The same fault stands in mix.py: lines 40 and 44 share bank 3, and the hvT flip waits on both, ticked before the heN copy of line 19. The he mark is later on the same DVE clock, so it covers both.

~~~diff
--- a/src/aftf/mix.py
+++ b/src/aftf/mix.py
@@ -41,7 +41,7 @@
         q, full = project(K, s, 2, "wq2")
         s.act.wait(full)
         gate = s.act.tick(nc.scalar.activation(out=sig[:, :], in_=q, func=ACTF.Sigmoid, bias=vec[:, BQ : BQ + 1], scale=1.0))
-        hv = flip(K, s, a.half(3)[:, 512:1024], hvT, hvN, both)
+        hv = flip(K, s, a.half(3)[:, 512:1024], hvT, hvN, he)
         s.dve.wait(weigh(K, s, 4, heN, he))
         part = s.dve.tick(nc.vector.reciprocal(rden[:, :], a.bank(4)))
         s.dve.wait(weigh(K, s, 5, hvN, hv), part)
--- a/src/w2v/attend.py
+++ b/src/w2v/attend.py
@@ -22,10 +22,10 @@
             self.exps.append(weigh(K, s, g, self.todo[i], i, self.exps[i - 2 : i - 1], self.flipped[i - 4 : i - 3]))
         if 0 <= i - 1 < n:
             self.scaled.append(scale(K, s, i - 1, self.exps[i - 1]))
+        if 0 <= i - 4 < n:
+            copied.append(copy(K, s, self.todo[i - 4], i - 4, self.flipped[i - 4]))
         if 0 <= i - 3 < n:
             self.flipped.append(flip(K, s, i - 3, self.scaled[i - 3], copied[i - 4 : i - 3]))
-        if 0 <= i - 4 < n:
-            copied.append(copy(K, s, self.todo[i - 4], i - 4, self.flipped[i - 4]))
         if i - 4 in self.ends:
             self.mixed.append(mix(K, s, g, self.ends[i - 4], copied[i - 6 : i - 4], self.mixed[-1:]))
         self.i += 1
~~~

The conflict on bank 4 in attendA0 should be gone, because each flip now waits on the previous unit's copy, and bank 3 in mix is ordered through he. The check likely passes; a fault in the new schedule order, which was not read in full, would be the likeliest remaining failure.

~~~text
tile_stack_w2v_aftf_olmo1.py: 35 modules, 1009 lines
Relative error of output 0 in the simulator: 3.563e-03
Relative error of output 1 in the simulator: 4.766e-03
Relative error of output 2 in the simulator: 5.773e-03
1 passed
~~~

The fix was run again with one part left out at a time (lines of the changed kernel):
- src/aftf/mix.py:44: needed; without it: E   concourse.bass_interp.WorkerRaceCondition: Worker process crashed during simulation: 1 (exit code 1), 3 (exit code 1), 4 (exit code 1), 5 (exit code 1), 6 (exit code 1), 7 (exit code 1), 8 (exit c
- src/w2v/attend.py:25: needed; without it: E   concourse.bass_interp.WorkerFailure: Worker process crashed during simulation: 1 (exit code 1), 2 (exit code 1), 3 (exit code 1), 4 (exit code 1), 5 (exit code 1), 6 (exit code 1), 7 (exit code 1)
- src/w2v/attend.py:27: needed; without it: E   concourse.bass_interp.WorkerRaceCondition: Worker process crashed during simulation: 1 (exit code 1), 2 (exit code 1), 3 (exit code 1), 4 (exit code 1), 5 (exit code 1), 6 (exit code 1), 7 (exit c

## Why

In src/w2v/attend.py the change put all flips and copies on half(4), but step called flip before copy. The slice copied[i-4:i-3] was therefore empty, so flip made PE wait on scaled[i-3] without a copy's mark. The first run reported PsumBankConflict on bank 4 in attendA0, an Activation read against a PE write. In src/aftf/mix.py both flips shared bank 3, and the hvT flip waited on mark both, ticked before the heN copy. With both files patched, the check passed; with the mix.py line left out, it ended in WorkerRaceCondition, its printed text cut before any bank. The attend.py leave-outs drop or double the copy, so they do not isolate its order.

Here, flips reusing a bank within a section held where PE waited on a recorded mark of that bank's preceding copy; without that wait, the changed kernel failed.

Read before the verdict: src/common/arena.py:1-60, src/common/section.py:1-60, src/w2v/attend.py:1-80, lib/concourse/tile_rust.pyi:847-926, docs/trainium-docs/programming-models/02-tile.md:116-180, src/w2v/plan.py:1-52, docs/trainium-docs/memories/02-psum.md:181-215, src/aftf/mix.py:1-58, src/aftf/plan.py:1-60.
